# Will this change to a Trainium2 kernel pass its check?

The kernel runs 3 model parts in a row (siglip, confl, internlm) on the 8 cores of one Trainium2 chip. It is written with Tile and Bass and kept as a source tree under src/, which a build step joins into one file. The check builds it, runs it in the instruction-level simulator with the race detector on, and compares the outputs with a reference. The source before the change passes.

## The change

~~~diff
--- a/src/common/consts.py
+++ b/src/common/consts.py
@@ -17,6 +17,7 @@
     v.wait_ge(s.con_pool, 1)
     v.drain()
     v.tensor_copy(a["ident32"][:, :], ident[:, :])
+    v.tensor_reduce(a["parity"][:, :], ident[:, :].rearrange("p (n z) -> p z n", z=2), AX.X, ALU.add)
     v.tensor_reduce(fold[:, :], ident[:, :].rearrange("p (g t) -> p t g", g=4), AX.X, ALU.add)
     v.tensor_copy(selg[:, :].rearrange("p (g t) -> p g t", g=4), ident[0:4, 0:4].unsqueeze(2).broadcast_to([4, 4, 32]))
     src = ident[:, :].rearrange("p (g u i) -> p g u i", g=4, u=2)[:, :, 1, :].unsqueeze(1).broadcast_to([128, 2, 4, 16])
--- a/src/common/own.py
+++ b/src/common/own.py
@@ -5,7 +5,7 @@
 ALU = mybir.AluOpType
 BANK = 5
 BIAS = (0, 1, 4, 5, 6, 7)
-DIRECT = ((3, 4), (2, 3, 4, 5))
+DIRECT = ((0, 3, 4), (0, 2, 3, 4, 5))
 HALVED = (2, 5)
 def place(a, h, k, W):
     return a.f32(BANK + h, W) if k in DIRECT[h] else a["xown"][:, h, 0:W]
--- a/src/common/plan.py
+++ b/src/common/plan.py
@@ -13,7 +13,7 @@
     return out
 def constants():
     yield chain(0, 2176, ("ident", BF, 128, 128), ("sel", BF, 128, 2, 32), ("gsum", F, 128, 128), ("selg", BF, 4, 128),
-                ("perm", BF, 128, 128), ("fold", F, 128, 32), ("ident32", F, 128, 128), ("junk", F, 128, 8), ("ones", F, 128, 1))
+                ("perm", BF, 128, 128), ("fold", F, 128, 32), ("ident32", F, 128, 128), ("junk", F, 128, 8), ("ones", F, 128, 1), ("parity", F, 128, 2))
     yield chain(208352, 208896, ("ones1", F, 1, 128), ("eps", F, 1, 2, 2))
     yield chain(2176, 11072, ("biasA", BF, 128, 9), ("gainA", F, 128, 9), ("vecS", F, 128, 64),
                 ("vecC", F, 128, 64), ("taps", F, 128, 17), ("brow", BF, 4, 8, 288), ("qkvb", F, 128, 6))
@@ -40,14 +40,14 @@
     yield chain(68288, 70336, ("inverse", BF, 128, 3, 128))
     yield chain(67776, 86272, ("it1", F, 128, 256), ("it2", F, 128, 128), ("rot", F, 128, 128), ("prod", F, 128, 256), ("vT", BF, 128, 128),
                 ("vN", BF, 128, 128), ("qI", BF, 128, 128, 2), ("sT", F, 128, 256), ("im", F, 128, 6), ("isum", F, 128, 10),
-                ("iP", F, 128, 2, 128), ("iPb", BF, 128, 2, 128), ("idiag", BF, 128, 2, 128), ("iPT", BF, 128, 128, 2), ("mixI", BF, 128, 2, 128), ("y2o", BF, 128, 256),
+                ("iP", F, 128, 2, 128), ("iPz", BF, 128, 2, 2, 2, 64), ("idiag", BF, 128, 2, 128), ("iPT", BF, 128, 2, 64, 2, 2), ("irm", F, 128, 2, 2), ("mixI", BF, 128, 2, 128), ("y2o", BF, 128, 256),
                 ("rms1", F, 128, 1), ("rms", F, 128, 1), ("rscale", F, 128, 1))
 def weights():
     yield chain(86272, 94464, ("normS", BF, 128, 2, 288), ("normL", BF, 128, 10, 256))
     yield chain(94880, 128480, ("sw_qkv", BF, 128, 3, 9, 144), ("sw_o", BF, 128, 2, 1152), ("sw_up", BF, 128, 9, 538), ("sw_down", BF, 128, 5, 1152))
-    yield chain(94464, 102656, ("v0", BF, 128, 32, 128))
-    yield chain(102656, 110848, ("v1", BF, 128, 32, 128))
-    yield chain(112096, 128480, ("v2", BF, 128, 32, 128), ("v3", BF, 128, 32, 128))
+    yield chain(94464, 102656, ("v0", BF, 128, 16, 2, 128))
+    yield chain(102656, 110848, ("v1", BF, 128, 16, 2, 128))
+    yield chain(112096, 128480, ("v2", BF, 128, 16, 2, 128), ("v3", BF, 128, 16, 2, 128))
     yield chain(128480, 175584, ("cw_f1up", BF, 128, 8, 512), ("cw_f1down", BF, 128, 4, 1024), ("cw_qkv", BF, 128, 3, 8, 128), ("cw_o", BF, 128, 1, 1024),
                 ("cw_pw1", BF, 128, 2, 8, 128), ("cw_pw2", BF, 128, 1, 1024), ("cw_f2up", BF, 128, 8, 512), ("cw_f2down", BF, 128, 4, 1024))
     yield chain(128480, 144864, ("iw_q", BF, 128, 16, 256), ("iw_k", BF, 128, 16, 128), ("iw_v", BF, 128, 16, 128))
--- a/src/common/sems.py
+++ b/src/common/sems.py
@@ -3,7 +3,7 @@
 vec_in1 vec_in2 vec_in3 qk_pe qk_dve qk_act v_pe
 v_act v_dve res_pe h1_act h1_dve vec_in cst_dve vec_pe vec_dve rot_pe rot_dve
 rot_act tab_pe tab_dve norm_in row_in glu_pe glu_act glu_dve cv_pe cv_dve cv_tr
-cv_act sent sent0 il_rms norm_in2 y2_pe y2_act kt_pe kt_act il_pe il_dve il_act il_sq fold_dve il_fold
+cv_act sent sent0 il_rms il_rm il_pt norm_in2 y2_pe y2_act kt_pe kt_act il_pe il_dve il_act il_sq fold_dve il_fold
 fold_pe fold_w fold_k hand_pe y_dve""".split()
 HALVES = ["own_pe", "own_dve", "own_act", "res_in"]
 REMOTE = ["gat0", "gat1", "sct00", "sct01", "sct10", "sct11", "conv", "yout0", "yout1", "yout2", "last", "free", "hello", "rms"]
--- a/src/confl/chain.py
+++ b/src/confl/chain.py
@@ -6,7 +6,7 @@
     own.total(nc, a, s, h, k, W)
     own.update(nc, a, s, h, k, W, factor)
 def handover(nc, a, s, h, k, Ws):
-    v, t, x, y, ps = nc.vector, nc.tensor, a["xown"][:, h, :], a[f"y0_{h}"], a.f32(own.BANK + h, Ws)
+    v, t, x, y, ps, new = nc.vector, nc.tensor, a["xown"][:, h, :], a[f"y0_{h}"], a.f32(own.BANK + h, Ws), a.f32(7, W)
     own.seed(nc, a, s, h, k, Ws)
     own.total(nc, a, s, h, k, Ws)
     v.drain()
@@ -14,10 +14,10 @@
     v.tensor_tensor(y[:, :], ps, x[:, 0:Ws], own.ALU.add).then_inc(s.y_dve, 1)
     t.wait_ge(s.y_dve, h + 1)
     for g, lo, n, src, first in MOVES:
-        t.matmul(ps[32 * g : 32 * g + 32, lo : lo + n], a["ident"][:, 32 * src : 32 * src + 32], y[:, first : first + n], start=True, stop=True, skip_group_check=True)
-    own.epsilon(nc, a, h, k, False).then_inc(s.hand_pe, 1)
+        i = t.matmul(new[32 * g : 32 * g + 32, lo : lo + n], a["ident"][:, 32 * src : 32 * src + 32], y[:, first : first + n], start=True, stop=True, skip_group_check=True)
+    i.then_inc(s.hand_pe, 1)
     v.wait_ge(s.hand_pe, h + 1)
-    v.tensor_copy(x[:, 0:W], ps[:, 0:W])
+    v.tensor_copy(x[:, 0:W], new)
     v.drain()
     own.rows(nc, a, s, h, x[:, 0:W])
 def norm(a, n):
--- a/src/internlm/mix.py
+++ b/src/internlm/mix.py
@@ -20,18 +20,22 @@
 def values(nc, a, s, stream):
     t, n = nc.tensor, B // 2
     t.wait_ge(s.il_dve, 6)
-    t.wait_ge(s.il_act, 3)
+    t.wait_ge(s.il_act, 6)
+    weights = a["iPT"][:, :, :, :, :].rearrange("p g n x z -> p n x z g")
     for half, bank in enumerate(BANKS):
         ps, mine = a.f32(bank, 2 * n), slice(half * n, half * n + n)
         out = ps.rearrange("p (g b) -> p b g", g=2)
         t.matmul(ps.rearrange("p (g b) -> p g b", g=2), a["vN"][:, :], a["idiag"][:, :, mine], start=True, stop=False, skip_group_check=True)
-        for b in range(B)[mine]:
+        for b in range(half * n, half * n + n, 2):
             part, c = divmod(b, plan.VB)
-            if b % plan.KB == 0 and b // plan.KB in plan.VAL:
-                t.wait_ge(*stream.at(plan.VAL[b // plan.KB]))
-            x = t.matmul(out[:, b - half * n, :], a[f"v{part}"][:, c, :], a["iPT"][:, b, :], start=False, stop=b % n == n - 1, skip_group_check=True)
+            if b % plan.KB == 0:
+                for which in (0, 100):
+                    t.wait_ge(*stream.at(plan.VAL[b // plan.KB] + which))
+            for i in range(2):
+                last = b % n == n - 2 and i == 1
+                x = t.matmul(out[:, b % n : b % n + 2, :], a[f"v{part}"][:, c // 2, i, :], weights[:, b // 2, i, :, :], start=False, stop=last, skip_group_check=True)
         x.then_inc(s.il_pe, 1)
-        nc.vector.wait_ge(s.il_pe, 10 + half)
+        nc.vector.wait_ge(s.il_pe, 9 + half)
         nc.vector.tensor_copy(a["mixI"][:, :, mine], ps.rearrange("p (g b) -> p g b", g=2)).then_inc(s.il_dve, 1)
 def gather(nc, a, s):
     nc.gpsimd.wait_ge(s.il_dve, 8)
@@ -47,7 +51,7 @@
         r, g = divmod(k, 2)
         x = t.matmul(ps, a["hall0"][:, r, g * 128 : g * 128 + 128], a["iw_o"][:, k, :], start=False, stop=k == 15, skip_group_check=True)
     x.then_inc(s.il_pe, 1)
-    nc.vector.wait_ge(s.il_pe, 12)
+    nc.vector.wait_ge(s.il_pe, 11)
     nc.vector.tensor_copy(a["y2o"][:, :], ps).then_inc(s.il_dve, 1)
     nc.gpsimd.wait_ge(s.il_dve, 9)
     outputs.send_columns(nc, s, a["y2all"], a["y2o"][:, :], s.last)
--- a/src/internlm/plan.py
+++ b/src/internlm/plan.py
@@ -1,5 +1,5 @@
 KEY = range(40, 48)
-VAL = {first: 50 + first for first in range(7)}
+VAL = range(50, 58)
 W = range(60, 66)
 WO = 66
 KB, KQ, VB = 16, 8, 32
@@ -12,11 +12,13 @@
     src = ins["internlm_k_past"].rearrange("(c b) k (q r) e -> c (b k q) (r e)", b=KB, q=KQ)
     for c in chunks:
         stream.load(eng, KEY[c], a["kTc"][:, KB * c : KB * c + KB, :].rearrange("p b e -> p (b e)"), src[c, :, :])
-def values(eng, a, stream, ins, first, end):
-    src = ins["internlm_v_past"].rearrange("b k s e -> s (b k) e")
-    c, lo = divmod(KB * first, VB)
-    n = KB * (end - first)
-    stream.load(eng, VAL[first], a[f"v{c}"][:, lo : lo + n, :], src[:, KB * first : KB * end, :])
+def values(eng, a, stream, ins, chunks):
+    for c in chunks:
+        src = ins["internlm_v_past"][KB * c : KB * c + KB].rearrange("(n z) k (p x) e -> z p (n k) (x e)", z=2, x=2)
+        part, lo = divmod(KB * c, VB)
+        for z in range(2):
+            out = a[f"v{part}"][64 * z : 64 * z + 64, lo // 2 : lo // 2 + KB // 2, :, :].rearrange("p n x e -> p n (x e)")
+            stream.load(eng, VAL[c] + 100 * (1 - z), out, src[z])
 def weights(eng, a, stream, ins):
     for i, n in enumerate("qkv"):
         for t in range(2):
--- a/src/internlm/scores.py
+++ b/src/internlm/scores.py
@@ -58,18 +58,27 @@
     d.drain()
     d.reciprocal(t[:, 6:8], t[:, 4:6])
     d.drain()
-    for g in range(2):
-        x = d.tensor_scalar(a["iPb"][:, g, :], a["iP"][:, g, :], t[:, 6 + g : 7 + g], None, ALU.mult)
+    rm = a["irm"]
+    d.tensor_tensor(rm[:, :, :], t[:, 6:8].unsqueeze(1).broadcast_to([128, 2, 2]), a["parity"][:, :].unsqueeze(2).broadcast_to([128, 2, 2]), ALU.mult).then_inc(s.il_rm, 1)
+    d.drain()
+    sc.wait_ge(s.il_rm, 1)
+    for z in range(2):
+        p = a["iP"][:, :, :].rearrange("b g (p x) -> b g x p", x=2)
+        x = d.tensor_scalar(a["iPz"][:, 0, :, z, :], p[:, 0], rm[:, z, 0:1], None, ALU.mult)
+        y = sc.activation(a["iPz"][:, 1, :, z, :], p[:, 1], ACT.Copy, scale=rm[:, z, 1:2])
     x.then_inc(s.il_dve, 1)
+    y.then_inc(s.il_act, 1)
     d.tensor_scalar(t[:, 8:10], t[:, 2:4], r, None, ALU.mult)
     d.drain()
     for g in range(2):
         d.tensor_scalar(a["idiag"][:, g, :], a["ident"][:, :], t[:, 8 + g : 9 + g], t[:, 6 + g : 7 + g], ALU.mult, ALU.mult)
-    nc.tensor.wait_ge(s.il_dve, 5)
-    pt = a.b16(4, 256)
-    for g in range(2):
-        x = nc.tensor.transpose(pt[:, g * 128 : g * 128 + 128], a["iPb"][:, g, :], a["ident"][:, :])
-    x.then_inc(s.il_pe, 1)
-    d.wait_ge(s.il_pe, 9)
-    d.tensor_copy(a["iPT"][:, :, :], pt.rearrange("p (g b) -> p b g", g=2)).then_inc(s.il_dve, 1)
+    for g, (ready, bank, eng, done) in enumerate(((s.il_dve, 4, d, s.il_dve), (s.il_act, 6, sc, s.il_act))):
+        nc.tensor.wait_ge(ready, 5)
+        pt = a.b16(bank, 256)
+        for x in range(2):
+            i = nc.tensor.transpose(pt[:, x * 128 : x * 128 + 128], a["iPz"][:, g, x, :, :].rearrange("b z p -> b (z p)"), a["ident"][:, :])
+        i.then_inc(s.il_pt, 1)
+        eng.wait_ge(s.il_pt, g + 1)
+        src, out = pt.rearrange("p (x n z) -> p n x z", x=2, z=2), a["iPT"][:, g, :, :, :]
+        (eng.copy if g else eng.tensor_copy)(out, src).then_inc(done, 1)
 
--- a/src/prologue.py
+++ b/src/prologue.py
@@ -38,7 +38,7 @@
 def bulk(nc, a, s, stream, ins, rows, pid):
     wait = lambda sem, n: nc.sync.wait_ge(sem, ARRIVE * n)
     keys = lambda *r: iplan.keys(nc.sync, a, stream, ins, range(*r))
-    values = lambda *r: iplan.values(nc.sync, a, stream, ins, *r)
+    values = lambda *r: iplan.values(nc.sync, a, stream, ins, range(*r))
     wait(s.gat[1], 1)
     splan.load_rest(nc, a, s, stream, ins)
     cplan.load_first(nc, a, stream, ins)
@@ -59,7 +59,7 @@
     wait(s.gat[1], 4)
     cplan.load_gated(nc, a, s, ins, pid)
     iplan.weights(nc.sync, a, stream, ins)
-    values(0, 1)
+    values(2)
     wait(s.sct[1][1], 4)
     keys(6, 7)
     wait(s.gat[1], 5)
@@ -68,15 +68,14 @@
     wait(s.conv, 1)
     cplan.load_last(nc.sync, a, stream, ins, cplan.F2DOWN)
     wait(s.sct[1][1], 5)
+    values(2, 3)
+    wait(s.gat[0], 6)
+    values(3, 4)
+    wait(s.sct[1][1], 6)
+    values(4, 5)
+    wait(s.gat[1], 7)
     iplan.last(nc.sync, a, stream, ins)
-    wait(s.gat[0], 6)
-    values(1, 2)
-    wait(s.sct[1][1], 6)
-    for c in (2, 3, 4):
-        values(c, c + 1)
-    wait(s.gat[1], 7)
-    values(5, 6)
-    values(6, 8)
+    values(5, 8)
 def columns(nc, a, s, vs, vt, vc):
     ps = a.f32(7, vs.w)
     nc.tensor.wait_ge(s.col_act, 1)
--- a/src/schedule.py
+++ b/src/schedule.py
@@ -31,10 +31,12 @@
     warm(nc, a, 5, 4)
     schain.settle(nc, a, s, 0)
     own.launch(nc, a, s, 0, 0, 288)
+    own.save(nc, a, s, 0, 0, 288)
     schain.collect(nc, a, s, 1)
     warm(nc, a, 4, 4)
     schain.settle(nc, a, s, 1)
     own.launch(nc, a, s, 1, 0, 288)
+    own.save(nc, a, s, 1, 0, 288)
     warm(nc, a, 7, 4)
     up_bias = a["vecS"][:, vs.col["b_up"] : vs.col["b_up"] + 4], S("b_up_t")
     sff.up(nc, a, s, stream, 0, up_bias, {})
@@ -54,6 +56,7 @@
     nc.tensor.wait_ge(s.tab_dve, 3)
     key(0)
     nc.tensor.wait_ge(s.up_act, 14)
+    warm(nc, a, 9, 0)
     up1(1, {2: lambda: got(0, 2, 0.5), 3: lambda: go(0, 2, 1)})
     down1(1, {})
     nc.gpsimd.wait_ge(s.sct[1][1], ARRIVE * 3)
@@ -63,6 +66,7 @@
     got(1, 2, 0.5, True)
     go(1, 2, 1)
     nc.tensor.wait_ge(s.kt_act, 4)
+    warm(nc, a, 10, 0)
     cqkv.project(nc, a, s, stream, 0, 4, C1)
     out(1, 2)
     cqkv.rotate(nc, a, s, 0)
@@ -108,6 +112,7 @@
         for c in (5, 6) if h else ():
             key(c)
         keep(h, 4)
+    warm(nc, a, 7, 2)
     up2 = lambda j, h, hooks: ff.up(nc, a, s, stream, h, "f2", 18 + 4 * j, 6, C("b_f2up"), cplan.F2UP, hooks)
     down2 = lambda j, h, hooks, later=None: ff.down(nc, a, s, stream, h, "f2", 18 + 4 * j, (48 + 4 * j, 36 + 4 * j, 12), cplan.F2DOWN, hooks, later)
     for t in range(2):
~~~

## Review

The diff changes the il_act and il_pe thresholds in mix.py and adds increments in scores.py, so the counts must be rebuilt from the source. Which increments and waits on il_pe, il_dve and il_act precede the changed lines in src/internlm/scores.py, and which PSUM banks does each engine use there?

~~~text
$ cat -n src/internlm/scores.py | sed -n '1,80p'
1	from concourse import mybir
2	from src.common import mlp
3	from src.common.exchange import ARRIVE
4	from src.internlm.config import B, SCALE
5	ALU = mybir.AluOpType
6	ACT = mybir.ActivationFunctionType
7	AX = mybir.AxisListType
8	LATE = 96
9	def cached(nc, a, s, hook):
10	    t, ps = nc.tensor, a.f32(2, 256)
11	    out = ps.rearrange("p (g b) -> p b g", g=2)
12	    for bank in (2, 3):
13	        mlp.free(nc, s, bank)
14	    t.wait_ge(s.il_dve, 2)
15	    for b in range(B):
16	        if b == LATE:
17	            t.wait_ge(s.il_dve, 3)
18	            for g in range(2):
19	                x = t.matmul(fresh(a)[:, g : g + 1], a["prod"][:, g * B : g * B + B], a["ones"][:, 0:1], start=True, stop=True, skip_group_check=True)
20	            x.then_inc(s.il_pe, 1)
21	        x = t.matmul(out[:, b, :], a["kTc"][:, b, :], a["qI"][:, b, :], start=b == 0, stop=b == B - 1, skip_group_check=True)
22	    x.then_inc(s.il_pe, 1)
23	    nc.scalar.wait_ge(s.il_pe, 6)
24	    nc.scalar.copy(a["sT"][:, :], ps).then_inc(s.il_act, 1)
25	    t.wait_ge(s.il_act, 1)
26	    t.transpose(a.b16(6, B), a["vT"][:, :], a["ident"][:, :]).then_inc(s.il_pe, 1)
27	    nc.scalar.wait_ge(s.il_pe, 7)
28	    nc.scalar.copy(a["vN"][:, :], a.b16(6, B)).then_inc(s.il_act, 1)
29	    t.wait_ge(s.il_act, 2)
30	    for g in range(2):
31	        x = t.transpose(a.f32(3, 256)[:, g * 128 : g * 128 + 128], a["sT"][:, g * 128 : g * 128 + 128], a["ident32"][:, :])
32	    x.then_inc(s.il_pe, 1)
33	    hook()
34	def fresh(a):
35	    return a.bank[1][:, 256:258]
36	def softmax(nc, a, s, gap):
37	    v, sc = a.f32(3, 256).rearrange("p (g s) -> p g s", g=2), nc.scalar
38	    d, m, t, r, scale = nc.vector, a["im"], a["isum"], a["rms"][:, 0:1], a["rscale"][:, 0:1]
39	    sn = m[:, 4:6]
40	    d.wait_ge(s.rms, ARRIVE)
41	    d.tensor_scalar(scale, r, SCALE, None, ALU.mult)
42	    d.wait_ge(s.il_pe, 5)
43	    d.tensor_scalar(sn, fresh(a), r, None, ALU.mult)
44	    d.wait_ge(s.il_pe, 8)
45	    d.tensor_reduce(m[:, 0:2], v, AX.X, ALU.max)
46	    d.drain()
47	    d.tensor_tensor(m[:, 0:2], m[:, 0:2], sn, ALU.max)
48	    d.drain()
49	    d.tensor_scalar(m[:, 2:4], m[:, 0:2], scale, -1.0, ALU.mult, ALU.mult).then_inc(s.il_dve, 1)
50	    sc.wait_ge(s.il_dve, 4)
51	    for g in range(2):
52	        sc.activation(a["iP"][:, g, :], v[:, g, :], ACT.Exp, bias=m[:, 2 + g : 3 + g], scale=scale, accum_out=t[:, g : g + 1])
53	        x = sc.activation(t[:, 2 + g : 3 + g], sn[:, g : g + 1], ACT.Exp, bias=m[:, 2 + g : 3 + g], scale=scale)
54	    x.then_inc(s.il_act, 1)
55	    gap()
56	    d.wait_ge(s.il_act, 4)
57	    d.tensor_tensor(t[:, 4:6], t[:, 0:2], t[:, 2:4], ALU.add)
58	    d.drain()
59	    d.reciprocal(t[:, 6:8], t[:, 4:6])
60	    d.drain()
61	    for g in range(2):
62	        x = d.tensor_scalar(a["iPb"][:, g, :], a["iP"][:, g, :], t[:, 6 + g : 7 + g], None, ALU.mult)
63	    x.then_inc(s.il_dve, 1)
64	    d.tensor_scalar(t[:, 8:10], t[:, 2:4], r, None, ALU.mult)
65	    d.drain()
66	    for g in range(2):
67	        d.tensor_scalar(a["idiag"][:, g, :], a["ident"][:, :], t[:, 8 + g : 9 + g], t[:, 6 + g : 7 + g], ALU.mult, ALU.mult)
68	    nc.tensor.wait_ge(s.il_dve, 5)
69	    pt = a.b16(4, 256)
70	    for g in range(2):
71	        x = nc.tensor.transpose(pt[:, g * 128 : g * 128 + 128], a["iPb"][:, g, :], a["ident"][:, :])
72	    x.then_inc(s.il_pe, 1)
73	    d.wait_ge(s.il_pe, 9)
74	    d.tensor_copy(a["iPT"][:, :, :], pt.rearrange("p (g b) -> p b g", g=2)).then_inc(s.il_dve, 1)
~~~

Inside scores.py il_act rises at lines 24, 28 and 54, while line 56 waits for 4, so another increment lies outside those lines; line 26 uses bank 6 and the diff adds a transpose there. Where over src/ is each of il_act, il_pe, il_dve, and each softmax or own save call and tile iPT or iPb, written?

~~~text
$ grep -rnE 's\.il_(act|pe|dve)|softmax\(|\bsave\(|iPT|iPb|DIRECT' src
src/schedule.py:28:    keep = lambda h, k: own.save(nc, a, s, h, k, 256)
src/schedule.py:143:    scores.softmax(nc, a, s, lambda: own.add(nc, a, s, 0, 5, 256, 0.5))
src/internlm/mix.py:22:    t.wait_ge(s.il_dve, 6)
src/internlm/mix.py:23:    t.wait_ge(s.il_act, 3)
src/internlm/mix.py:32:            x = t.matmul(out[:, b - half * n, :], a[f"v{part}"][:, c, :], a["iPT"][:, b, :], start=False, stop=b % n == n - 1, skip_group_check=True)
src/internlm/mix.py:33:        x.then_inc(s.il_pe, 1)
src/internlm/mix.py:34:        nc.vector.wait_ge(s.il_pe, 10 + half)
src/internlm/mix.py:35:        nc.vector.tensor_copy(a["mixI"][:, :, mine], ps.rearrange("p (g b) -> p g b", g=2)).then_inc(s.il_dve, 1)
src/internlm/mix.py:37:    nc.gpsimd.wait_ge(s.il_dve, 8)
src/internlm/mix.py:49:    x.then_inc(s.il_pe, 1)
src/internlm/mix.py:50:    nc.vector.wait_ge(s.il_pe, 12)
src/internlm/mix.py:51:    nc.vector.tensor_copy(a["y2o"][:, :], ps).then_inc(s.il_dve, 1)
src/internlm/mix.py:52:    nc.gpsimd.wait_ge(s.il_dve, 9)
src/internlm/spread.py:10:    v.transpose(a["hsend1"][:, 0:256].rearrange("p (c t) -> p c t", c=8), y.rearrange("p (q c) -> p c q", c=8)).then_inc(s.il_dve, 1)
src/internlm/spread.py:13:    nc.gpsimd.wait_ge(s.il_dve, 1)
src/internlm/spread.py:19:    nc.tensor.matmul(a.f32(BANK, 1), a["gsum"][:, :], a["mv"][:, 1, 0:1], start=True, stop=True).then_inc(s.il_pe, 1)
src/internlm/spread.py:22:    v.wait_ge(s.il_pe, 1)
src/internlm/scores.py:14:    t.wait_ge(s.il_dve, 2)
src/internlm/scores.py:17:            t.wait_ge(s.il_dve, 3)
src/internlm/scores.py:20:            x.then_inc(s.il_pe, 1)
src/internlm/scores.py:22:    x.then_inc(s.il_pe, 1)
src/internlm/scores.py:23:    nc.scalar.wait_ge(s.il_pe, 6)
src/internlm/scores.py:24:    nc.scalar.copy(a["sT"][:, :], ps).then_inc(s.il_act, 1)
src/internlm/scores.py:25:    t.wait_ge(s.il_act, 1)
src/internlm/scores.py:26:    t.transpose(a.b16(6, B), a["vT"][:, :], a["ident"][:, :]).then_inc(s.il_pe, 1)
src/internlm/scores.py:27:    nc.scalar.wait_ge(s.il_pe, 7)
src/internlm/scores.py:28:    nc.scalar.copy(a["vN"][:, :], a.b16(6, B)).then_inc(s.il_act, 1)
src/internlm/scores.py:29:    t.wait_ge(s.il_act, 2)
src/internlm/scores.py:32:    x.then_inc(s.il_pe, 1)
src/internlm/scores.py:36:def softmax(nc, a, s, gap):
src/internlm/scores.py:42:    d.wait_ge(s.il_pe, 5)
src/internlm/scores.py:44:    d.wait_ge(s.il_pe, 8)
src/internlm/scores.py:49:    d.tensor_scalar(m[:, 2:4], m[:, 0:2], scale, -1.0, ALU.mult, ALU.mult).then_inc(s.il_dve, 1)
src/internlm/scores.py:50:    sc.wait_ge(s.il_dve, 4)
src/internlm/scores.py:54:    x.then_inc(s.il_act, 1)
src/internlm/scores.py:56:    d.wait_ge(s.il_act, 4)
src/internlm/scores.py:62:        x = d.tensor_scalar(a["iPb"][:, g, :], a["iP"][:, g, :], t[:, 6 + g : 7 + g], None, ALU.mult)
src/internlm/scores.py:63:    x.then_inc(s.il_dve, 1)
src/internlm/scores.py:68:    nc.tensor.wait_ge(s.il_dve, 5)
src/internlm/scores.py:71:        x = nc.tensor.transpose(pt[:, g * 128 : g * 128 + 128], a["iPb"][:, g, :], a["ident"][:, :])
(58 lines in all)
~~~

The output was cut at 40 of 58 lines: mix.py and spread.py each add il_pe increments, schedule.py line 143 has softmax with own.add as gap, and the remaining lines likely lie in src/internlm/qkv.py after scores.py. Since spread.py line 19 raises il_pe once, which counts do the lines of src/internlm/qkv.py add before line 20 of scores.py, and does a first il_act come from there?

~~~text
$ cat -n src/internlm/qkv.py | sed -n '1,60p'
1	from concourse import mybir
2	from src.common import tokens
3	from src.common.exchange import ARRIVE
4	from src.internlm import plan
5	from src.internlm.config import B, K
6	ALU = mybir.AluOpType
7	OUT = ((0, 0), (0, B), (1, 0), (7, 0))
8	HALF = (slice(0, 64), slice(64, 128))
9	def fold(nc, a, s, stream, gains, t):
10	    v = nc.vector
11	    for i in range(3):
12	        v.wait_ge(*stream.at(plan.W[2 * i + t]))
13	    t and v.drain()
14	    for part in (a["iw_q"], a["iw_k"], a["iw_v"]):
15	        for c in range(K):
16	            w, g = part[:, c, :], gains[:, c : c + 1]
17	            if t:
18	                x = v.scalar_tensor_tensor(w, part[:, K + c, :], g, w, ALU.mult, ALU.add)
19	            else:
20	                x = v.tensor_scalar(w, w, g, None, ALU.mult)
21	    x.then_inc(s.il_fold, 1)
22	def project(nc, a, s, arrived):
23	    t = nc.tensor
24	    t.wait_ge(s.il_fold, 2)
25	    t.wait_ge(s.kt_act, 16)
26	    t.wait_ge(s.gat[1], ARRIVE * arrived)
27	    for m, (bank, lo) in enumerate(OUT):
28	        part, first = ((a["iw_q"], 0), (a["iw_q"], B), (a["iw_k"], 0), (a["iw_v"], 0))[m]
29	        for c in range(K):
30	            w = part[:, c, first : first + B]
31	            x = t.matmul(a.bank[bank][:, lo : lo + B], w, tokens.tile(a["hall1"], c, 1), start=c == 0, stop=c == K - 1)
32	        m and x.then_inc(s.il_pe, 1)
33	    nc.scalar.wait_ge(s.il_pe, 4)
34	    nc.scalar.copy(a["vT"][:, :], a.f32(7, B)).then_inc(s.il_act, 1)
35	def angles(nc, a):
36	    nc.vector.tensor_scalar(a["taps"][HALF[1], 16:17], a["taps"][HALF[1], 16:17], -1.0, None, ALU.mult)
37	def turn(nc, a, ps, tmp, out):
38	    v, cos, sin = nc.vector, a["taps"][:, 15:16], a["taps"][:, 16:17]
39	    for z in range(2):
40	        v.tensor_scalar(tmp[HALF[z], :], ps[HALF[1 - z], :], sin[HALF[1 - z], :], None, ALU.mult)
41	    v.drain()
42	    return v.scalar_tensor_tensor(out, ps, cos, tmp, ALU.mult, ALU.add)
43	def rotate(nc, a, s):
44	    v = nc.vector
45	    q = a["qI"][:, :, :].rearrange("p b g -> p g b")
46	    by_group = lambda t: t.rearrange("p (g b) -> p g b", g=2)
47	    v.wait_ge(s.il_pe, 2)
48	    turn(nc, a, by_group(a.f32(0, 2 * B)), by_group(a["it1"][:, :]), q).then_inc(s.il_dve, 1)
49	    v.wait_ge(s.il_pe, 3)
50	    turn(nc, a, a.f32(1, B), a["it2"][:, 0:B], a["rot"][:, :])
51	    v.drain()
52	    k = a["rot"][:, :].unsqueeze(1).broadcast_to([128, 2, B])
53	    v.tensor_tensor(by_group(a["prod"][:, :]), q, k, ALU.mult).then_inc(s.il_dve, 1)
~~~

qkv.py line 34 gives the first il_act, so Exp is 4, the iPz write 5 and the ACT copy 6; qkv.py line 32 and scores.py bring il_pe to 8, so 9, 10 and 11 fit. Open from the diff: iteration 0 kept in PSUM by DIRECT, transposes in bank 6, memory of it tiles, early value loads. What do place, save and add in own.py do for k=0?

~~~text
$ cat -n src/common/own.py | sed -n '1,75p'
1	from concourse import mybir
2	from src.common import exchange
3	from src.common.exchange import ARRIVE
4	from src.common.rsqrt import rsqrt1
5	ALU = mybir.AluOpType
6	BANK = 5
7	BIAS = (0, 1, 4, 5, 6, 7)
8	DIRECT = ((3, 4), (2, 3, 4, 5))
9	HALVED = (2, 5)
10	def place(a, h, k, W):
11	    return a.f32(BANK + h, W) if k in DIRECT[h] else a["xown"][:, h, 0:W]
12	def ones(a, h, k):
13	    return (a["selh"], a["selgh"]) if k in DIRECT[h] and k in HALVED else (a["sel"], a["selg"])
14	def stat(a, h):
15	    return a.bank[BANK + h][:, 500:502]
16	def epsilon(nc, a, h, k, first):
17	    return nc.tensor.matmul(stat(a, h), a["ones1"][:, :], a["eps"][:, int(k > 0), :], start=first, stop=False, skip_group_check=True)
18	def seed(nc, a, s, h, k, W):
19	    t, ps, direct = nc.tensor, a.f32(BANK + h, W), k in DIRECT[h]
20	    t.wait_ge(s.own_dve[h], 2 * k + 2)
21	    t.wait_ge(s.own_act[h], sum(j < k for j in DIRECT[h]))
22	    if direct:
23	        t.matmul(ps, a["ident32"][:, :], a["xown"][:, h, 0:W], start=True, stop=False, skip_group_check=True)
24	    epsilon(nc, a, h, k, not direct)
25	    t.matmul(ps, ones(a, h, k)[1][:, :], a["brow"][:, BIAS[k], 0:W], start=False, stop=False, skip_group_check=True)
26	def total(nc, a, s, h, k, W):
27	    t, ps, recv, sel = nc.tensor, a.f32(BANK + h, W), a[f"recv{h}"], ones(a, h, k)[0]
28	    for u in range(2):
29	        t.wait_ge(s.sct[h][u], ARRIVE * (k + 1))
30	        for g in range(4):
31	            i = t.matmul(ps[32 * g : 32 * g + 32, :], sel[:, u, :], recv[:, u, g * W : g * W + W], start=False, stop=u == 1, skip_group_check=True)
32	    i.then_inc(s.own_pe[h], 1)
33	def add(nc, a, s, h, k, W, factor):
34	    v, x = nc.vector, a["xown"][:, h, 0:W]
35	    v.drain()
36	    v.wait_ge(s.own_pe[h], 2 * k + 2)
37	    if k not in DIRECT[h]:
38	        v.scalar_tensor_tensor(x, a.f32(BANK + h, W), factor, x, ALU.mult, ALU.add)
39	        v.drain()
40	def update(nc, a, s, h, k, W, factor=1.0):
41	    add(nc, a, s, h, k, W, factor)
42	    rows(nc, a, s, h, place(a, h, k, W))
43	def rows(nc, a, s, h, x):
44	    v, st, mv = nc.vector, a["st"][:, h, :], a["mv"][:, h, :]
45	    v.bn_stats(st, x)
46	    v.drain()
47	    v.bn_aggr(mv, st)
48	    v.drain()
49	    v.scalar_tensor_tensor(mv[:, 1:2], mv[:, 0:1], mv[:, 0:1], mv[:, 1:2], ALU.mult, ALU.add).then_inc(s.own_dve[h], 1)
50	def average(nc, a, s, h, k):
51	    nc.tensor.wait_ge(s.own_dve[h], 2 * k + 3)
52	    nc.tensor.matmul(stat(a, h), a["gsum"][:, :], a["mv"][:, h, :], start=False, stop=True, skip_group_check=True).then_inc(s.own_pe[h], 1)
53	def moments(nc, a, s, h, k):
54	    v, ps, tot = nc.vector, stat(a, h), a["tot"][:, h, :]
55	    v.wait_ge(s.own_pe[h], 2 * k + 3)
56	    v.tensor_scalar(tot[:, 2:3], ps[:, 0:1], ps[:, 0:1], ps[:, 1:2], ALU.mult, ALU.subtract)
57	    return ps[:, 0:1], rsqrt1(v, tot[:, 2:3], a["nw"][:, h, :])
58	def normalize(nc, a, s, h, k, W, gain, bias):
59	    v, xn, tmp = nc.vector, a[f"xn{h}"][:, 0:W], a[f"tmp{h}"][:, 0:W]
60	    mean, r = moments(nc, a, s, h, k)
61	    v.scalar_tensor_tensor(tmp, place(a, h, k, W), mean, gain, ALU.subtract, ALU.mult)
62	    v.drain()
63	    v.scalar_tensor_tensor(xn, tmp, r, bias, ALU.mult, ALU.add)
64	    turn(nc, a, s, h, W)
65	def turn(nc, a, s, h, W):
66	    v, xn, K = nc.vector, a[f"xn{h}"][:, 0:W], W // 32
67	    v.drain()
68	    v.transpose(a[f"hsend{h}"][:, 0:W].rearrange("p (c t) -> p c t", c=K), xn.rearrange("p (q c) -> p c q", c=K)).then_inc(s.own_dve[h], 1)
69	def save(nc, a, s, h, k, W):
70	    nc.scalar.wait_ge(s.own_dve[h], 2 * k + 4)
71	    nc.scalar.copy(a["xown"][:, h, 0:W], place(a, h, k, W)).then_inc(s.own_act[h], 1)
72	def launch(nc, a, s, h, k, W, hold=True):
73	    nc.gpsimd.wait_ge(s.own_dve[h], 2 * k + 4)
74	    exchange.gather(nc, s, a[f"hall{h}"][:, :, 0:W], a[f"hsend{h}"][:, 0:W], s.gat[h])
75	    if hold:
~~~

The lines of own.py decide what each k writes; the order of those calls is in schedule.py, which the diff changes in four hunks. In which order do launch, save and warm run?

~~~text
$ cat -n src/schedule.py | sed -n '14,93p'
14	from src.siglip import attn as sattn
15	from src.siglip import chain as schain
16	from src.siglip import ff as sff
17	from src.siglip import start
18	ACT = mybir.ActivationFunctionType
19	BF = mybir.dt.bfloat16
20	def blocks(nc, a, s, stream, vs, vc, full):
21	    S, C = (lambda n: a["vecS"][:, vs.col[n] :]), (lambda n: a["vecC"][:, vc.col[n] :])
22	    C1 = lambda n: C(n)[:, 0:1]
23	    key = lambda c: keys.chunk(nc, a, s, stream, c, (4, 7))
24	    got = lambda h, k, factor, seeded=False: chain.collect(nc, a, s, h, k, factor, seeded)
25	    take = lambda h: chain.handover(nc, a, s, h, 1, 288)
26	    go = lambda h, k, n: chain.settle(nc, a, s, h, k, n)
27	    out = lambda h, k: own.launch(nc, a, s, h, k, 256)
28	    keep = lambda h, k: own.save(nc, a, s, h, k, 256)
29	    sattn.run(nc, a, s, stream)
30	    table(nc, a, ACT.Gelu_apprx_tanh, 0)
31	    warm(nc, a, 5, 4)
32	    schain.settle(nc, a, s, 0)
33	    own.launch(nc, a, s, 0, 0, 288)
34	    schain.collect(nc, a, s, 1)
35	    warm(nc, a, 4, 4)
36	    schain.settle(nc, a, s, 1)
37	    own.launch(nc, a, s, 1, 0, 288)
38	    warm(nc, a, 7, 4)
39	    up_bias = a["vecS"][:, vs.col["b_up"] : vs.col["b_up"] + 4], S("b_up_t")
40	    sff.up(nc, a, s, stream, 0, up_bias, {})
41	    tables.loaded(nc, s, stream)
42	    tables.expand(nc, a, s, stream, a["taps"])
43	    cqkv.clear(nc, a, s)
44	    sff.down(nc, a, s, stream, 0, {})
45	    sff.up(nc, a, s, stream, 1, up_bias, {3: lambda: take(0), 4: lambda: go(0, 1, 0)})
46	    sff.down(nc, a, s, stream, 1, {1: lambda: out(0, 1)})
47	    table(nc, a, ACT.Silu, 1)
48	    tables.turn(nc, a, s)
49	    warm(nc, a, 3, 4)
50	    up1 = lambda h, hooks: ff.up(nc, a, s, stream, h, "f1", 10 + 4 * h, 3, C("b_f1up"), cplan.F1UP, hooks)
51	    down1 = lambda h, hooks: ff.down(nc, a, s, stream, h, "f1", 10 + 4 * h, (24 + 4 * h, 20 + 4 * h, 4), cplan.F1DOWN, hooks)
52	    up1(0, {2: lambda: take(1), 3: lambda: go(1, 1, 0)})
53	    down1(0, {0: lambda: out(1, 1)})
54	    nc.tensor.wait_ge(s.tab_dve, 3)
55	    key(0)
56	    nc.tensor.wait_ge(s.up_act, 14)
57	    up1(1, {2: lambda: got(0, 2, 0.5), 3: lambda: go(0, 2, 1)})
58	    down1(1, {})
59	    nc.gpsimd.wait_ge(s.sct[1][1], ARRIVE * 3)
60	    out(0, 2)
61	    own.seed(nc, a, s, 1, 2, 256)
62	    key(1)
63	    got(1, 2, 0.5, True)
64	    go(1, 2, 1)
65	    nc.tensor.wait_ge(s.kt_act, 4)
66	    cqkv.project(nc, a, s, stream, 0, 4, C1)
67	    out(1, 2)
68	    cqkv.rotate(nc, a, s, 0)
69	    warm(nc, a, 4, 5)
70	    cqkv.project(nc, a, s, stream, 1, 4, C1)
71	    table(nc, a, ACT.Exp, 2)
72	    cqkv.rotate(nc, a, s, 1)
73	    keep(1, 2)
74	    outputs.send(nc, s, s.yout0, *((full[0], a[f"y0_{h}"][:, :], h) for h in range(2)))
75	    attn.run(nc, a, s, stream, 8, 4, (32, 28, 4), 3)
76	    table(nc, a, ACT.Sigmoid, 3)
77	    go(0, 3, 2)
78	    out(0, 3)
79	    key(2)
80	    keep(0, 3)
81	    got(1, 3, 1.0, True)
82	    go(1, 3, 2)
83	    out(1, 3)
84	    keep(1, 3)
85	    for b in range(4):
86	        mlp.free(nc, s, b)
87	    warm(nc, a, 5, 2)
88	    conv.glu(nc, a, s, stream, 0, 5, C1)
89	    warm(nc, a, 4, 2)
90	    conv.glu(nc, a, s, stream, 1, 5, C1)
91	    table(nc, a, ACT.Silu, 4)
92	    nc.tensor.wait_ge(s.kt_act, 6)
93	    conv.taps(nc, a, s)
~~~

own.py lines 19 to 24 and 69 to 71 pair save of k=0 with the own_act count that seed reads for k=1. Still open: handover now writes bank 7, transposes write bank 6, warm uses unstated banks, new bytes of the it tiles. Which lines over src/ name PSUM banks 0, 4, 6 and 7, BANKS lists or the definition of warm?

~~~text
$ grep -rnE '(f32|b16)\([0-9a-z]+,|bank\[|BANKS?\b.*=|\(4, 7\)|\(7, |def (warm|free|f32|b16)|for bank|xown' src
src/prologue.py:27:    ps = a.f32(7, vs.w)
src/prologue.py:67:    keys(7, 8)
src/prologue.py:81:    ps = a.f32(7, vs.w)
src/schedule.py:23:    key = lambda c: keys.chunk(nc, a, s, stream, c, (4, 7))
src/internlm/mix.py:6:BANKS = (7, 4)
src/internlm/mix.py:11:    nc.tensor.matmul(a.f32(2, 256), a["perm"][:, :], a["y1_1"][:, :], start=True, stop=True).then_inc(s.y2_pe, 1)
src/internlm/mix.py:13:    nc.scalar.copy(a["y2"][:, :], a.f32(2, 256)).then_inc(s.y2_act, 1)
src/internlm/mix.py:25:        ps, mine = a.f32(bank, 2 * n), slice(half * n, half * n + n)
src/internlm/spread.py:6:BANK = 6
src/internlm/spread.py:19:    nc.tensor.matmul(a.f32(BANK, 1), a["gsum"][:, :], a["mv"][:, 1, 0:1], start=True, stop=True).then_inc(s.il_pe, 1)
src/internlm/scores.py:10:    t, ps = nc.tensor, a.f32(2, 256)
src/internlm/scores.py:12:    for bank in (2, 3):
src/internlm/scores.py:26:    t.transpose(a.b16(6, B), a["vT"][:, :], a["ident"][:, :]).then_inc(s.il_pe, 1)
src/internlm/scores.py:28:    nc.scalar.copy(a["vN"][:, :], a.b16(6, B)).then_inc(s.il_act, 1)
src/internlm/scores.py:31:        x = t.transpose(a.f32(3, 256)[:, g * 128 : g * 128 + 128], a["sT"][:, g * 128 : g * 128 + 128], a["ident32"][:, :])
src/internlm/scores.py:35:    return a.bank[1][:, 256:258]
src/internlm/scores.py:37:    v, sc = a.f32(3, 256).rearrange("p (g s) -> p g s", g=2), nc.scalar
src/internlm/scores.py:69:    pt = a.b16(4, 256)
src/internlm/qkv.py:7:OUT = ((0, 0), (0, B), (1, 0), (7, 0))
src/internlm/qkv.py:31:            x = t.matmul(a.bank[bank][:, lo : lo + B], w, tokens.tile(a["hall1"], c, 1), start=c == 0, stop=c == K - 1)
src/internlm/qkv.py:34:    nc.scalar.copy(a["vT"][:, :], a.f32(7, B)).then_inc(s.il_act, 1)
src/internlm/qkv.py:48:    turn(nc, a, by_group(a.f32(0, 2 * B)), by_group(a["it1"][:, :]), q).then_inc(s.il_dve, 1)
src/internlm/qkv.py:50:    turn(nc, a, a.f32(1, B), a["it2"][:, 0:B], a["rot"][:, :])
src/common/warm.py:1:def warm(nc, a, n, bank):
src/common/arena.py:5:BANKS = 8
src/common/arena.py:21:        return [self.t[n][(slice(None),) * len(self.t[n].shape)] for n in names] + [self.bank[b][:, :] for b in banks]
src/common/arena.py:24:    def f32(self, i, n=512):
src/common/arena.py:25:        return self.bank[i][:, 0:n]
src/common/arena.py:26:    def b16(self, i, n=1024):
src/common/arena.py:27:        return self.bank[i][:, :].bitcast(BF16)[:, 0:n]
src/common/mlp.py:22:def free(nc, s, bank):
src/common/mlp.py:35:        ps, on_dve = a.f32(bank, cols), q in dve
src/common/plan.py:22:    yield chain(11072, 22528, ("xown", F, 128, 2, 288), *both("xn", BF, 288), *both("tmp", F, 288),
src/common/own.py:6:BANK = 5
src/common/own.py:11:    return a.f32(BANK + h, W) if k in DIRECT[h] else a["xown"][:, h, 0:W]
src/common/own.py:15:    return a.bank[BANK + h][:, 500:502]
src/common/own.py:23:        t.matmul(ps, a["ident32"][:, :], a["xown"][:, h, 0:W], start=True, stop=False, skip_group_check=True)
src/common/own.py:34:    v, x = nc.vector, a["xown"][:, h, 0:W]
src/common/own.py:71:    nc.scalar.copy(a["xown"][:, h, 0:W], place(a, h, k, W)).then_inc(s.own_act[h], 1)
src/common/attention.py:7:PV = ((2, 2), (4, 7))
(48 lines in all)
~~~

The listing, cut at 40 of 48 lines, showed bank 6 in spread.py line 19 and scores.py line 26, the banks (4, 7) that key passes to keys.chunk in schedule.py line 23, warm(nc, a, n, bank), and BANKS = (7, 4) in mix.py. mix.py line 48 accumulates with start=False into a ps whose bank was not shown. Which bank is it, and when is it seeded against the new bank 6 transposes?

~~~text
$ cat -n src/internlm/mix.py | sed -n '1,56p'
1	from src.common import exchange, mlp, outputs
2	from src.common.exchange import ARRIVE
3	from src.common.warm import warm
4	from src.internlm import plan
5	from src.internlm.config import B
6	BANKS = (7, 4)
7	OUT = 0
8	def residual(nc, a, s):
9	    mlp.free(nc, s, 2)
10	    nc.tensor.wait_ge(s.y_dve, 3)
11	    nc.tensor.matmul(a.f32(2, 256), a["perm"][:, :], a["y1_1"][:, :], start=True, stop=True).then_inc(s.y2_pe, 1)
12	    nc.scalar.wait_ge(s.y2_pe, 1)
13	    nc.scalar.copy(a["y2"][:, :], a.f32(2, 256)).then_inc(s.y2_act, 1)
14	    s.pieces[2] = (s.y2_act, 1)
15	def columns(a):
16	    return a["recv1"][:, 0:1, 0:256]
17	def scatter(nc, a, s):
18	    nc.gpsimd.wait_ge(s.y2_act, 1)
19	    exchange.scatter(nc, s, columns(a), a["y2"][:, :].unsqueeze(1), s.free)
20	def values(nc, a, s, stream):
21	    t, n = nc.tensor, B // 2
22	    t.wait_ge(s.il_dve, 6)
23	    t.wait_ge(s.il_act, 3)
24	    for half, bank in enumerate(BANKS):
25	        ps, mine = a.f32(bank, 2 * n), slice(half * n, half * n + n)
26	        out = ps.rearrange("p (g b) -> p b g", g=2)
27	        t.matmul(ps.rearrange("p (g b) -> p g b", g=2), a["vN"][:, :], a["idiag"][:, :, mine], start=True, stop=False, skip_group_check=True)
28	        for b in range(B)[mine]:
29	            part, c = divmod(b, plan.VB)
30	            if b % plan.KB == 0 and b // plan.KB in plan.VAL:
31	                t.wait_ge(*stream.at(plan.VAL[b // plan.KB]))
32	            x = t.matmul(out[:, b - half * n, :], a[f"v{part}"][:, c, :], a["iPT"][:, b, :], start=False, stop=b % n == n - 1, skip_group_check=True)
33	        x.then_inc(s.il_pe, 1)
34	        nc.vector.wait_ge(s.il_pe, 10 + half)
35	        nc.vector.tensor_copy(a["mixI"][:, :, mine], ps.rearrange("p (g b) -> p g b", g=2)).then_inc(s.il_dve, 1)
36	def gather(nc, a, s):
37	    nc.gpsimd.wait_ge(s.il_dve, 8)
38	    exchange.gather(nc, s, a["hall0"][:, :, 0:256], a["mixI"][:, :, :].rearrange("p g b -> p (g b)"), s.gat[0])
39	def project(nc, a, s, stream, arrived):
40	    t, ps = nc.tensor, a.f32(OUT, 256)
41	    t.wait_ge(*stream.at(plan.WO))
42	    t.wait_ge(s.free, ARRIVE)
43	    t.matmul(ps, a["ident"][:, :], columns(a)[:, 0, :], start=True, stop=False, skip_group_check=True)
44	    warm(nc, a, 10, 1)
45	    t.wait_ge(s.gat[0], ARRIVE * arrived)
46	    for k in range(16):
47	        r, g = divmod(k, 2)
48	        x = t.matmul(ps, a["hall0"][:, r, g * 128 : g * 128 + 128], a["iw_o"][:, k, :], start=False, stop=k == 15, skip_group_check=True)
49	    x.then_inc(s.il_pe, 1)
50	    nc.vector.wait_ge(s.il_pe, 12)
51	    nc.vector.tensor_copy(a["y2o"][:, :], ps).then_inc(s.il_dve, 1)
52	    nc.gpsimd.wait_ge(s.il_dve, 9)
53	    outputs.send_columns(nc, s, a["y2all"], a["y2o"][:, :], s.last)
~~~

mix.py line 7 puts the output in bank 0 and line 43 seeds it later, so no bank 6 accumulation stands there; bank 4 is read before il_dve 6, for which line 22 waits. The prologue hunk loads value chunks 1, 2 and 3 behind earlier gates, and the it chain grows. Which tiles share 94464 to 110848, and 67776 onwards?

~~~text
$ cat -n src/common/plan.py | sed -n '1,70p'
1	from concourse import mybir
2	BF, F = mybir.dt.bfloat16, mybir.dt.float32
3	SLAB = 208896
4	def chain(o, end, *items):
5	    out = {}
6	    for name, dtype, *shape in items:
7	        n = 4 if dtype == F else 2
8	        for s in shape[1:]:
9	            n *= s
10	        out[name] = (o, shape, dtype)
11	        o += -(-n // 32) * 32
12	    assert o <= end, (items[0][0], o, end)
13	    return out
14	def constants():
15	    yield chain(0, 2176, ("ident", BF, 128, 128), ("sel", BF, 128, 2, 32), ("gsum", F, 128, 128), ("selg", BF, 4, 128),
16	                ("perm", BF, 128, 128), ("fold", F, 128, 32), ("ident32", F, 128, 128), ("junk", F, 128, 8), ("ones", F, 128, 1))
17	    yield chain(208352, 208896, ("ones1", F, 1, 128), ("eps", F, 1, 2, 2))
18	    yield chain(2176, 11072, ("biasA", BF, 128, 9), ("gainA", F, 128, 9), ("vecS", F, 128, 64),
19	                ("vecC", F, 128, 64), ("taps", F, 128, 17), ("brow", BF, 4, 8, 288), ("qkvb", F, 128, 6))
20	def owner():
21	    both = lambda name, dtype, n: ((name + "0", dtype, 128, n), (name + "1", dtype, 128, n))
22	    yield chain(11072, 22528, ("xown", F, 128, 2, 288), *both("xn", BF, 288), *both("tmp", F, 288),
23	                *both("hsend", BF, 288), ("st", F, 128, 2, 6), ("mv", F, 128, 2, 2), ("tot", F, 128, 2, 4), ("nw", F, 128, 2, 8),
24	                *both("y0_", BF, 288), *both("y1_", BF, 256), ("y2", BF, 128, 256),
25	                ("selh", BF, 128, 2, 32), ("selgh", BF, 4, 128))
26	def exchange():
27	    both = lambda name, *shape: ((name + "0", BF, *shape), (name + "1", BF, *shape))
28	    yield chain(22528, 55296, *both("hall", 128, 8, 288), *both("part", 128, 2, 1152), *both("recv", 128, 2, 1152), *both("hid", 128, 5, 256))
29	    yield chain(50176, 55296, ("y2all", BF, 128, 8, 256))
30	    yield chain(31744, 40960, ("h1", BF, 128, 9, 512))
31	    yield chain(50176, 55296, ("x64", BF, 64, 1152))
32	def scratch():
33	    yield chain(55296, 67776, ("qT", BF, 128, 2, 512), ("kT", BF, 128, 2, 512), ("V", BF, 128, 4, 144), ("P", BF, 128, 3, 512),
34	                ("PT", BF, 128, 2, 512), ("mixT", BF, 128, 2, 512), ("sm", F, 128, 4, 4))
35	    yield chain(55296, 67776, ("rowS", BF, 1, 5632))
36	    yield chain(67776, 86272, ("cs", BF, 128, 2, 4, 32), ("cexp", BF, 128, 8, 128), ("cosT", BF, 128, 512), ("sinT", BF, 128, 512),
37	                ("swap", BF, 128, 128), ("diag", BF, 128, 15, 128), ("uT", BF, 128, 526), ("qraw", BF, 128, 512), ("kraw", BF, 128, 512),
38	                ("vraw", BF, 128, 2, 256), ("rt", F, 128, 2, 256), ("sig", F, 128, 2, 256), ("cst", F, 128, 4, 6), ("cmv", F, 128, 4, 2),
39	                ("csq", F, 128, 2, 4), ("ctot", F, 128, 2, 4), ("cstall", F, 128, 8, 8), ("cn", BF, 128, 4, 128))
40	    yield chain(68288, 70336, ("inverse", BF, 128, 3, 128))
41	    yield chain(67776, 86272, ("it1", F, 128, 256), ("it2", F, 128, 128), ("rot", F, 128, 128), ("prod", F, 128, 256), ("vT", BF, 128, 128),
42	                ("vN", BF, 128, 128), ("qI", BF, 128, 128, 2), ("sT", F, 128, 256), ("im", F, 128, 6), ("isum", F, 128, 10),
43	                ("iP", F, 128, 2, 128), ("iPb", BF, 128, 2, 128), ("idiag", BF, 128, 2, 128), ("iPT", BF, 128, 128, 2), ("mixI", BF, 128, 2, 128), ("y2o", BF, 128, 256),
44	                ("rms1", F, 128, 1), ("rms", F, 128, 1), ("rscale", F, 128, 1))
45	def weights():
46	    yield chain(86272, 94464, ("normS", BF, 128, 2, 288), ("normL", BF, 128, 10, 256))
47	    yield chain(94880, 128480, ("sw_qkv", BF, 128, 3, 9, 144), ("sw_o", BF, 128, 2, 1152), ("sw_up", BF, 128, 9, 538), ("sw_down", BF, 128, 5, 1152))
48	    yield chain(94464, 102656, ("v0", BF, 128, 32, 128))
49	    yield chain(102656, 110848, ("v1", BF, 128, 32, 128))
50	    yield chain(112096, 128480, ("v2", BF, 128, 32, 128), ("v3", BF, 128, 32, 128))
51	    yield chain(128480, 175584, ("cw_f1up", BF, 128, 8, 512), ("cw_f1down", BF, 128, 4, 1024), ("cw_qkv", BF, 128, 3, 8, 128), ("cw_o", BF, 128, 1, 1024),
52	                ("cw_pw1", BF, 128, 2, 8, 128), ("cw_pw2", BF, 128, 1, 1024), ("cw_f2up", BF, 128, 8, 512), ("cw_f2down", BF, 128, 4, 1024))
53	    yield chain(128480, 144864, ("iw_q", BF, 128, 16, 256), ("iw_k", BF, 128, 16, 128), ("iw_v", BF, 128, 16, 128))
54	    yield chain(144864, 153056, ("iw_o", BF, 128, 16, 256))
55	    yield chain(175584, SLAB, ("kTc", BF, 128, 128, 128))
56	    yield chain(191968, 208352, ("rowT", BF, 1, 2048), ("sg_qkv", BF, 128, 3, 9, 144))
57	    yield chain(175584, 191968, ("rowC", BF, 1, 4096))
58	def tables():
59	    for part in (constants, owner, exchange, scratch, weights):
60	        yield from part()
~~~

Those lines show v0 and v1 over sw_qkv, sw_o and sw_up, and rms1 moving from uT bytes to qraw bytes. handover writes bank 7 from a hook of sff.up and ff.up, and warm writes bank 0 beside them; scores.py line 13 uses mlp.free. Which banks do mlp's up and down use, and what frees one before reuse?

~~~text
$ cat -n src/common/mlp.py | sed -n '1,80p'
1	from concourse import mybir
2	from src.common import exchange, tokens
3	from src.common.exchange import ARRIVE
4	ACT = mybir.ActivationFunctionType
5	def up(nc, a, s, h, n, K, w, sizes, func, bias, arrived, loaded, hooks):
6	    t, hall, hid = nc.tensor, a[f"hall{h}"], a[f"hid{h}"]
7	    t.wait_ge(s.gat[h], ARRIVE * arrived)
8	    t.wait_ge(*loaded)
9	    for m, rows in enumerate(sizes):
10	        ps = a.f32((n + m) % 2, 256)
11	        free(nc, s, (n + m) % 2)
12	        if n + m > 1:
13	            t.wait_ge(s.up_act, n + m - 1)
14	        for c in range(K):
15	            i = t.matmul(ps[0:rows, :], w(c, m), tokens.half(hall, c), start=c == 0, stop=c == K - 1)
16	        i.then_inc(s.up_pe, 1)
17	        nc.scalar.wait_ge(s.up_pe, n + m + 1)
18	        nc.scalar.activation(hid[0:rows, m, :], ps[0:rows, :], func, bias=bias(m)[0:rows, 0:1]).then_inc(s.up_act, 1)
19	        hooks.get(m, lambda: None)()
20	def pieces(D):
21	    return [(u, lo, min(512, D - lo)) for u in range(2) for lo in range(0, D, 512)]
22	def free(nc, s, bank):
23	    if bank in s.pieces:
24	        nc.tensor.wait_ge(*s.pieces.pop(bank))
25	def steps(nc, a, s, h, n, D, lhs, sizes, w, ready, loaded, dve=(), later=None, banks=(2, 3)):
26	    t, part, count = nc.tensor, a[f"part{h}"], len(pieces(D)) // 2
27	    def copied(q):
28	        mine = sum(p in dve for p in range(q))
29	        return n[1] + q - mine, n[2] + mine
30	    def step(q, u, lo, cols):
31	        if q == 0:
32	            t.wait_ge(*loaded)
33	        bank = banks[(n[0] + q) % len(banks)]
34	        free(nc, s, bank)
35	        ps, on_dve = a.f32(bank, cols), q in dve
36	        s.pieces[bank] = (s.dn_dve, copied(q + 1)[1]) if on_dve else (s.dn_act, copied(q + 1)[0])
37	        for m, rows in enumerate(sizes):
38	            if q == 0 or (u == 1 and lo == 0):
39	                t.wait_ge(*ready[m] if q == 0 else ready[-1])
40	            i = t.matmul(ps, lhs(m, u), w[0:rows, m, lo : lo + cols], start=m == 0, stop=m == len(sizes) - 1)
41	        i.then_inc(s.dn_pe, 1)
42	        eng = nc.vector if on_dve else nc.scalar
43	        eng.wait_ge(s.dn_pe, n[0] + q + 1)
44	        out = part[:, u, lo : lo + cols]
45	        (eng.tensor_copy(out, ps) if on_dve else eng.copy(out, ps)).then_inc(s.dn_dve if on_dve else s.dn_act, 1)
46	        if q % count == count - 1:
47	            send = lambda: scatter(nc, a, s, h, u, D, copied(q + 1))
48	            send() if later is None else later.append(send)
49	    return [lambda q=q, p=p: step(q, *p) for q, p in enumerate(pieces(D))]
50	def down(todo, hooks):
51	    for q, step in enumerate(todo):
52	        step()
53	        hooks.get(q, lambda: None)()
54	def scatter(nc, a, s, h, u, D, copies):
55	    nc.gpsimd.wait_ge(s.dn_act, copies[0])
56	    nc.gpsimd.wait_ge(s.dn_dve, copies[1])
57	    exchange.scatter(nc, s, a[f"recv{h}"][:, u : u + 1, 0:D], a[f"part{h}"][:, u : u + 1, 0:D], s.sct[h][u])
~~~

mlp.py lines 10 to 13 put up in banks 0 and 1, and line 25 puts down in banks 2 and 3 unless banks is given, with s.pieces guarding reuse by free. Still open: who passes banks with 7, other writers of bank 7, keys above 99 in stream.load, and ACT.Copy with a tensor scale. Which lines over src/ show these?

~~~text
$ grep -rnE 'steps\(|banks=|(f32|b16)\((bank|7|BANK[A-Z]*|[a-z]+\.BANK|PS|[A-Z]+\[)|bank\[(7|b|i)|PV\b|ACT\.Copy|plan\.VAL|def (load|at|sem|chunk|handover|warm)\b|Stream|\+ 100|% 100|keys? (>|<|//)|self\.(sem|at|when|count|keys|n)\b' src
src/prologue.py:27:    ps = a.f32(7, vs.w)
src/prologue.py:81:    ps = a.f32(7, vs.w)
src/schedule.py:7:from src.common.stream import Stream
src/schedule.py:152:    s, stream = Sems(tc), Stream(tc)
src/internlm/mix.py:25:        ps, mine = a.f32(bank, 2 * n), slice(half * n, half * n + n)
src/internlm/mix.py:30:            if b % plan.KB == 0 and b // plan.KB in plan.VAL:
src/internlm/mix.py:31:                t.wait_ge(*stream.at(plan.VAL[b // plan.KB]))
src/internlm/spread.py:19:    nc.tensor.matmul(a.f32(BANK, 1), a["gsum"][:, :], a["mv"][:, 1, 0:1], start=True, stop=True).then_inc(s.il_pe, 1)
src/internlm/spread.py:23:    v.tensor_scalar(tot[:, 1:2], a.f32(BANK, 1), -1.0 / 256, -EPS, ALU.mult, ALU.add)
src/internlm/qkv.py:31:            x = t.matmul(a.bank[bank][:, lo : lo + B], w, tokens.tile(a["hall1"], c, 1), start=c == 0, stop=c == K - 1)
src/internlm/qkv.py:34:    nc.scalar.copy(a["vT"][:, :], a.f32(7, B)).then_inc(s.il_act, 1)
src/internlm/keys.py:4:def chunk(nc, a, s, stream, c, banks):
src/internlm/keys.py:9:        ps, n = a.b16(banks[i]), 2 * c + i
src/internlm/keys.py:19:        src = a.b16(banks[i]).rearrange("p (r b q) -> p b q r", r=GROUP, b=plan.KB)
src/common/warm.py:1:def warm(nc, a, n, bank):
src/common/warm.py:4:        nc.tensor.matmul(a.f32(bank), a["ident"][:, :], zeros, start=True, stop=True, skip_group_check=True)
src/common/arena.py:21:        return [self.t[n][(slice(None),) * len(self.t[n].shape)] for n in names] + [self.bank[b][:, :] for b in banks]
src/common/arena.py:25:        return self.bank[i][:, 0:n]
src/common/arena.py:27:        return self.bank[i][:, :].bitcast(BF16)[:, 0:n]
src/common/stream.py:2:class Stream:
src/common/stream.py:5:    def at(self, key):
src/common/stream.py:8:    def load(self, eng, key, out, in_):
src/common/mlp.py:25:def steps(nc, a, s, h, n, D, lhs, sizes, w, ready, loaded, dve=(), later=None, banks=(2, 3)):
src/common/mlp.py:35:        ps, on_dve = a.f32(bank, cols), q in dve
src/common/vectors.py:3:        self.n, self.w, self.col, self.loads, self.cuts = 0, 0, {}, [], []
src/common/vectors.py:7:        self.loads.append((self.n, n, ap))
src/common/vectors.py:11:                self.cuts += [(self.w, self.n + b * m + c, m // k, k, p) for p in starts]
src/common/vectors.py:13:        self.n += n
src/common/vectors.py:14:def load(eng, vec, row, sem, part=slice(None)):
src/common/own.py:11:    return a.f32(BANK + h, W) if k in DIRECT[h] else a["xown"][:, h, 0:W]
src/common/own.py:19:    t, ps, direct = nc.tensor, a.f32(BANK + h, W), k in DIRECT[h]
src/common/own.py:27:    t, ps, recv, sel = nc.tensor, a.f32(BANK + h, W), a[f"recv{h}"], ones(a, h, k)[0]
src/common/own.py:38:        v.scalar_tensor_tensor(x, a.f32(BANK + h, W), factor, x, ALU.mult, ALU.add)
src/common/attention.py:7:PV = ((2, 2), (4, 7))
src/common/attention.py:11:    nc.tensor.matmul(a.f32(SCORES[i % 3]), q(i % 2, i // 2), k(i % 2), start=True, stop=True).then_inc(s.at_s, 1)
src/common/attention.py:14:    nc.vector.tensor_reduce(a["sm"][:, i % 4, 0:1], a.f32(SCORES[i % 3]), AX.X, ALU.max, negate=True).then_inc(s.at_m, 1)
src/common/attention.py:20:    nc.scalar.activation(a["P"][:, i % 3, :], a.f32(SCORES[i % 3]), ACT.Exp, bias=sm[:, 0:1], accum_out=sm[:, 1:2]).then_inc(s.at_e, 1)
src/common/attention.py:49:    return a.bank[PV[i // 4][i % 2]][lo : lo + dh, col : col + 256]
src/confl/ff.py:11:    mlp.down(mlp.steps(nc, a, s, h, pieces, D, lhs, FF, a[f"cw_{f}down"], ready, stream.at(load), (), later), hooks)
src/confl/chain.py:8:def handover(nc, a, s, h, k, Ws):
(70 lines in all)
~~~

The output, cut at 40 of 70 lines, showed warm writing a whole bank with start=True and no free in its loop line, and ff.py line 11 using the default banks 2 and 3; banks in the siglip code, stream's body and ACT.Copy stayed unseen. The schedule hunk near line 112 adds warm into bank 2: which earlier wait on the tensor queue covers the copies out of bank 2?

~~~text
$ cat -n src/schedule.py | sed -n '91,150p'
91	    table(nc, a, ACT.Silu, 4)
92	    nc.tensor.wait_ge(s.kt_act, 6)
93	    conv.taps(nc, a, s)
94	    iqkv.angles(nc, a)
95	    for c in (3, 4):
96	        keys.chunk(nc, a, s, stream, c, (2, 3))
97	    for h in range(2):
98	        own.seed(nc, a, s, h, 4, 256)
99	    nc.tensor.wait_ge(s.kt_act, 10)
100	    conv.norm(nc, a, s, C1)
101	    for j, h in enumerate((1, 0)):
102	        conv.project(nc, a, s, stream, h, (40 + 4 * j, 32 + 2 * j, 8 + 2 * j), {})
103	    nc.tensor.wait_ge(s.cv_dve, 4)
104	    for h in (1, 0):
105	        got(h, 4, 1.0, True)
106	        go(h, 4, 3)
107	        out(h, 4)
108	        for c in (5, 6) if h else ():
109	            key(c)
110	        keep(h, 4)
111	    up2 = lambda j, h, hooks: ff.up(nc, a, s, stream, h, "f2", 18 + 4 * j, 6, C("b_f2up"), cplan.F2UP, hooks)
112	    down2 = lambda j, h, hooks, later=None: ff.down(nc, a, s, stream, h, "f2", 18 + 4 * j, (48 + 4 * j, 36 + 4 * j, 12), cplan.F2DOWN, hooks, later)
113	    for t in range(2):
114	        iqkv.fold(nc, a, s, stream, C(f"ilm_g{t}"), t)
115	    up2(0, 1, {})
116	    down2(0, 1, {})
117	    own.seed(nc, a, s, 1, 5, 256)
118	    up2(1, 0, {2: lambda: got(1, 5, 0.5, True)})
119	    def last_norm():
120	        own.average(nc, a, s, 1, 5)
121	        chain.final(nc, a, s, 1, 5)
122	        spread.turn(nc, a, s)
123	    def last_factor():
124	        spread.average(nc, a, s)
125	        spread.factor(nc, a, s)
126	    rest = []
127	    last_norm()
128	    down2(1, 0, {2: last_factor}, rest)
129	    spread.launch(nc, a, s)
130	    key(7)
131	    mix.residual(nc, a, s)
132	    nc.gpsimd.wait_ge(s.gat[1], ARRIVE * 7)
133	    for send in rest:
134	        send()
135	    mix.scatter(nc, a, s)
136	    warm(nc, a, 20, 0)
137	def tail(nc, a, s, full):
138	    outputs.send(nc, s, s.yout1, (full[2], a["y1_1"][:, :], 0))
139	    table(nc, a, ACT.Exp, 5)
140	    iqkv.project(nc, a, s, 7)
141	    iqkv.rotate(nc, a, s)
142	    scores.cached(nc, a, s, lambda: (own.seed(nc, a, s, 0, 5, 256), own.total(nc, a, s, 0, 5, 256)))
143	    scores.softmax(nc, a, s, lambda: own.add(nc, a, s, 0, 5, 256, 0.5))
144	    outputs.arrived(nc.scalar, s.yout1, 1)
145	    nc.scalar.nop().then_inc(s.fin1, 1)
146	def run(tc, ins, outs):
147	    nc = tc.nc
148	    ins = {n: t[(slice(None),) * len(t.shape)] for n, t in ins.items()}
149	    a = Arena(nc, plan.SLAB)
150	    for table in plan.tables():
~~~

Line 105 calls got(h, 4), whose total waits for sct of both halves, before the new warm in bank 2, and keep at lines 80, 84, 110 and 73 matches the own_act counts. Do other own_act readers, the tables code (banks 5, 6 or 7), the siglip chain, stream keys or ACT.Copy break what the change assumes?

~~~text
$ grep -rnE 'own_act|ACT\.Copy|own\.(update|rows|place|normalize)|tab_pe|tab_dve|self.*\bkey\b|^MOVES|y_dve|s\.(hand_pe|own_dve\[[01]\])|schain\.|rms1|ident32' src
src/schedule.py:32:    schain.settle(nc, a, s, 0)
src/schedule.py:34:    schain.collect(nc, a, s, 1)
src/schedule.py:36:    schain.settle(nc, a, s, 1)
src/schedule.py:54:    nc.tensor.wait_ge(s.tab_dve, 3)
src/schedule.py:167:        own.rows(nc, a, s, 0, own.place(a, 0, 5, 256))
src/schedule.py:170:        nc.gpsimd.wait_ge(s.y_dve, 4)
src/internlm/mix.py:10:    nc.tensor.wait_ge(s.y_dve, 3)
src/internlm/spread.py:16:    nc.gpsimd.remote_dma_broadcast_einops(a["rms"][:, :], a["rms1"][16:32, :], remote_sem=s.rms, local_sem=s.sent, repeat="R i f -> S (R i) f")
src/internlm/spread.py:26:    v.tensor_copy(a["rms1"][:, :], r).then_inc(s.il_rms, 1)
src/internlm/scores.py:31:        x = t.transpose(a.f32(3, 256)[:, g * 128 : g * 128 + 128], a["sT"][:, g * 128 : g * 128 + 128], a["ident32"][:, :])
src/common/warm.py:6:    nc.scalar.activation(a["junk"][0:1, i : i + 1], a["ident32"][0:1, 0:1], func)
src/common/stream.py:5:    def at(self, key):
src/common/stream.py:6:        i = self.place[key]
src/common/stream.py:8:    def load(self, eng, key, out, in_):
src/common/stream.py:9:        assert key not in self.place, key
src/common/stream.py:10:        i = self.place[key] = len(self.place)
src/common/consts.py:19:    v.tensor_copy(a["ident32"][:, :], ident[:, :])
src/common/plan.py:16:                ("perm", BF, 128, 128), ("fold", F, 128, 32), ("ident32", F, 128, 128), ("junk", F, 128, 8), ("ones", F, 128, 1))
src/common/plan.py:44:                ("rms1", F, 128, 1), ("rms", F, 128, 1), ("rscale", F, 128, 1))
src/common/own.py:21:    t.wait_ge(s.own_act[h], sum(j < k for j in DIRECT[h]))
src/common/own.py:23:        t.matmul(ps, a["ident32"][:, :], a["xown"][:, h, 0:W], start=True, stop=False, skip_group_check=True)
src/common/own.py:71:    nc.scalar.copy(a["xown"][:, h, 0:W], place(a, h, k, W)).then_inc(s.own_act[h], 1)
src/common/sems.py:5:rot_act tab_pe tab_dve norm_in row_in glu_pe glu_act glu_dve cv_pe cv_dve cv_tr
src/common/sems.py:7:fold_pe fold_w fold_k hand_pe y_dve""".split()
src/common/sems.py:8:HALVES = ["own_pe", "own_dve", "own_act", "res_in"]
src/confl/chain.py:3:MOVES = ((0, 0, 256, 0, 0), (1, 0, 32, 0, 256), (1, 32, 224, 1, 0), (2, 0, 64, 1, 224), (2, 64, 192, 2, 0), (3, 0, 96, 2, 192), (3, 96, 160, 3, 0))
src/confl/chain.py:7:    own.update(nc, a, s, h, k, W, factor)
src/confl/chain.py:14:    v.tensor_tensor(y[:, :], ps, x[:, 0:Ws], own.ALU.add).then_inc(s.y_dve, 1)
src/confl/chain.py:15:    t.wait_ge(s.y_dve, h + 1)
src/confl/chain.py:18:    own.epsilon(nc, a, h, k, False).then_inc(s.hand_pe, 1)
src/confl/chain.py:19:    v.wait_ge(s.hand_pe, h + 1)
src/confl/chain.py:22:    own.rows(nc, a, s, h, x[:, 0:W])
src/confl/chain.py:27:    own.normalize(nc, a, s, h, k, W, *norm(a, n))
src/confl/chain.py:29:    v, x, tmp, (gain, bias) = nc.vector, own.place(a, h, k, W), a[f"tmp{h}"][:, 0:W], norm(a, 4)
src/confl/chain.py:33:    v.scalar_tensor_tensor(a[f"y1_{h}"][:, :], tmp, r, bias, own.ALU.mult, own.ALU.add).then_inc(s.y_dve, 1)
src/confl/tables.py:14:    x.then_inc(s.tab_dve, 1)
src/confl/tables.py:21:    v.memset(a["uT"][:, :], 0.0).then_inc(s.tab_dve, 1)
src/confl/tables.py:24:    t.wait_ge(s.tab_dve, 1)
src/confl/tables.py:27:    x.then_inc(s.tab_pe, 1)
src/confl/tables.py:28:    v.wait_ge(s.tab_pe, 1)
(46 lines in all)
~~~

The result showed own.py line 21 as the sole own_act wait among the 40 of 46 lines printed, full MOVES coverage in confl/chain.py line 3, and stream.py line 9 rejecting repeated keys. It did not show ACT.Copy, the siglip chain, the banks in tables.py or stream.py line 7; these stay open. Does the changed kernel pass the check?

## Verdict

1. Counts. spread.py:19, qkv.py:32 (three) and scores.py:20, 22, 26, 32 bring il_pe to 8; without the transpose's increment, 9, 10 and 11 fit. il_act is 1 at qkv.py:34, then 2, 3, 4 in scores.py, so iPz gives 5 and the copy 6.
2. Softmax. Bank 6 held vT, copied at il_act 3; the new transpose waits for il_act 5. il_rm orders rm for ACT. The parity mask zeroes the other batch of each pair, so the paired matmuls give the same sums.
3. Memory. The it chain ends at 67776 + 9952 = 77728, below 86272. rms1, rms and rscale move from uT into qraw, likely dead after attention. v0 and v1 overlap sw_qkv, sw_o and sw_up, likely read before the earlier gates.
4. DIRECT with k=0. Each save adds own_act; seed for k=1 waits for it (own.py:21) before PSUM is overwritten. The siglip chain is open, likely built on the same helpers.
5. Handover. Bank 7 is written after y_dve, behind earlier DVE reads; average waits for the DVE copy before key(0). MOVES covers all 256 columns, and seed's epsilon survives.
6. Warm. Bank 0 follows up_act 14 or, likely, down's wait on hid.
7. Open: stream.py:7, tables.py banks, ACT.Copy with tensor scale. The reused PSUM banks weigh most; they come out ordered.

Forecast: passes.

## The check

~~~text
tile_stack_siglip_confl_internlm.py: 41 modules, 1606 lines
Relative error of output 0 in the simulator: 3.650e-03
Relative error of output 1 in the simulator: 4.978e-03
Relative error of output 2 in the simulator: 6.309e-03
1 passed
~~~

## What the pass rests on

The result showed that the changed kernel passes with three relative errors below 1e-2, but not why. The diff gives the g=1 half of iPT to the scalar engine, and values in src/internlm/mix.py waits for il_act 6. Does that count carry the order between the scalar engine's copy and the value matmuls?

The scalar engine's copy of the g=1 transposes from bank 6 into iPT raises il_act from 5 to 6, and the wait for 6 in values is what holds the tensor engine's matmuls until that half of iPT is written. il_dve 6 covers the g=0 half on the vector engine. With a wait for 5, already met before the g=1 transposes, nothing orders the copy with the matmuls that read both halves, so the kernel should fail with a data race on iPT, or with a read of bytes still belonging to an older tile there.

~~~diff
--- a/src/internlm/mix.py
+++ b/src/internlm/mix.py
@@ -20,7 +20,7 @@
 def values(nc, a, s, stream):
     t, n = nc.tensor, B // 2
     t.wait_ge(s.il_dve, 6)
-    t.wait_ge(s.il_act, 6)
+    t.wait_ge(s.il_act, 5)
     weights = a["iPT"][:, :, :, :, :].rearrange("p g n x z -> p n x z g")
     for half, bank in enumerate(BANKS):
         ps, mine = a.f32(bank, 2 * n), slice(half * n, half * n + n)
~~~

The build should succeed and the run should fail at iPT: likely a RaceCondition between the scalar engine's copy and a value matmul on the tensor engine, otherwise a potentially conflicting or uninitialized read of iPT.

~~~text
tile_stack_siglip_confl_internlm.py: 41 modules, 1606 lines
E   concourse.bass_interp.WorkerRaceCondition: Worker process crashed during simulation: 5 (exit code 1)
E   Worker 5 raised bass_rust.RaceCondition: Single-core race (core 4)
E   READ(timed_kernel/iPT_182) without proper synchronization with prior op WRITE(timed_kernel/iPT_182) which is Activation instruction #183, but this READ is only synchronized with Activation instructions through #182.
E   Prior Instruction I-4119 : ACT TensorCopy wait:S[il_pt]>=2 out=[dt.bfloat16@timed_kernel/iPT_182_set+256:[[512, 128], [1, 256]]] in=[dt.bfloat16@bank6_set:[[1024, 128], [2, 64], [128, 2], [1, 2]]]  update:S[il_act]++1 layer=timed_kernel
E   Current Instruction I-4272 :  PE Matmult wait:S[load2]>=48 out=[dt.float32@bank7_set:[[512, 128], [1, 2], [64, 2]]] in=[dt.bfloat16@timed_kernel/iPT_182_set:[[512, 128], [1, 2], [256, 2]], dt.bfloat16@timed_kernel/v0_195_set:[[4096, 128], [1, 128]]] start_tensor_calc=False stop_tensor_calc=False tile_size=(128, 128) tile_position=(0, 0)  layer=timed_kernel
E   Prior WRITE AP: PhysicalAccessPattern(ap=[[512, 128], [1, 256]], offset=256, dtype=dt.bfloat16, dynamic_ap_info=None, memref='timed_kernel/iPT_182', memsetref='timed_kernel/iPT_182_set', shape_register=None, bass_ap=None)
E   Current READ AP: PhysicalAccessPattern(ap=[[512, 128], [1, 2], [256, 2]], offset=0, dtype=dt.bfloat16, dynamic_ap_info=None, memref='timed_kernel/iPT_182', memsetref='timed_kernel/iPT_182_set', shape_register=None, bass_ap=None)
E   Shadow view of prior WRITE:2088
E   Shadow view of current READ:2092
E   Prior Instruction Traceback:
E     File "test_sim_stack_siglip_confl_internlm.py", line 1161, in test_tile_stack_siglip_confl_internlm
E       _rtest()
E     File "test_sim_stack_siglip_confl_internlm.py", line 867, in test_tile_stack_siglip_confl_internlm
E       _ret = tile_stack_siglip_confl_internlm_kernel(tc, ins, outs)
E     File "src/main.py:6, in tile_stack_siglip_confl_internlm_kernel
E       schedule__run(tc, ins, outs)
E     File "src/schedule.py:169, in schedule__run
E       schedule__tail(nc, a, s, full)
E     File "src/schedule.py:148, in schedule__tail
E       internlm_scores__softmax(nc, a, s, lambda: common_own__add(nc, a, s, 0, 5, 256, 0.5))
E     File "src/internlm/scores.py:83, in internlm_scores__softmax
E       (eng.copy if g else eng.tensor_copy)(out, src).then_inc(done, 1)
E   Current Instruction Traceback:
E     File "test_sim_stack_siglip_confl_internlm.py", line 1161, in test_tile_stack_siglip_confl_internlm
E       _rtest()
E     File "test_sim_stack_siglip_confl_internlm.py", line 867, in test_tile_stack_siglip_confl_internlm
E       _ret = tile_stack_siglip_confl_internlm_kernel(tc, ins, outs)
E     File "src/main.py:6, in tile_stack_siglip_confl_internlm_kernel
E       schedule__run(tc, ins, outs)
E     File "src/schedule.py:170, in schedule__run
E       internlm_mix__values(nc, a, s, stream)
E     File "src/internlm/mix.py:36, in internlm_mix__values
E       x = t.matmul(out[:, b % n : b % n + 2, :], a[f"v{part}"][:, c // 2, i, :], weights[:, b // 2, i, :, :], start=False, stop=last, skip_group_check=True)
E   caused by RuntimeError: in instruction I-4272: OpDebugInfo(OpDebugInfoData { op_name: None, tensorizer_id: None, filename: Some("tile_stack_siglip_confl_internlm.py"), lineno: Some(1118), bass_funcname: Some("internlm_mix__values"), kernel_name: Some("test_tile_stack_siglip_confl_internlm:timed_kernel"), 
1 failed
~~~

## Why

In src/internlm/scores.py the changed softmax lets the vector engine write the g=0 half of iPT, raising il_dve to 6, and the scalar engine copy the g=1 half from bank 6, raising il_act to 6. In src/internlm/mix.py, values waits for both counts before its matmuls read iPT. The changed kernel passed; with the il_act wait lowered to 5, worker 5 raised a RaceCondition between that copy, I-4119, and a value Matmult, I-4272. That isolates this one wait; the runs do not isolate handover's bank 7, iteration 0 in DIRECT, the added warm calls or the earlier value loads.

In these runs, the matmuls reading iPT held where the waits reached the counts raised by the copies that filled it, and failed where one such wait stopped one count short.

Read before the verdict: src/internlm/scores.py:1-80, src/internlm/qkv.py:1-60, src/common/own.py:1-75, src/schedule.py:14-93, src/internlm/mix.py:1-56, src/common/plan.py:1-70, src/common/mlp.py:1-80, src/schedule.py:91-150.
